# Will this change to a Trainium2 kernel pass its check?

The kernel runs 3 model parts in a row (switch, bloom560, glmedge) on the 8 cores of one Trainium2 chip. It is written with Tile and Bass and kept as a source tree under src/, which a build step joins into one file. The check builds it, runs it in the instruction-level simulator with the race detector on, and compares the outputs with a reference. The source before the change passes.

## The change

~~~diff
--- a/src/bloom560/sections.py
+++ b/src/bloom560/sections.py
@@ -43,7 +43,7 @@
     with section(
         k, "bloom_mlp",
         pe="ps zeros ones brow2 ident y0b got2 wo2 z3 h3t hid2 y1b " + " ".join(f"wd2_{i}" for i in range(8)),
-        act="ps zeros mv2 shift2 z3 h3t gm2f bm2f hid2 cols r3 gate3",
+        act="ps zeros mv2 shift2 z3 h3t gm2f bm2f hid2 cols r3 gate3 g3f w3g w3u",
         dve="g3 g3f w3u",
     ):
         gain = glm_load.load_gain(k)
@@ -63,10 +63,13 @@
         k.pe.wait(nc.sync, k.pe.n)
         glm_load.load_down(k)
         nc.scalar.preload_act_table_set(LN_EXP)
-        glm_mlp.fold(k, loaded, "gate", range(8))
+        fold = glm_mlp.Fold(k, loaded)
+        fold.multiply("gate")
+        fold.multiply("up")
+        fold.add("gate", range(8))
         done = mlp.down(k, gelu, late)
         warm(k, 3, 10)
-        glm_front.scale(k, glm_front.round_rows(k, done))
+        glm_front.scale(k, glm_front.round_rows(k, done, lambda: fold.add("up", range(4))))
         finished(k, k.dve, *"ps st2 mv2 shift2 z3 h3t gm2f bm2f junk3 r3 strip3 w3g z4".split())
-        glm_mlp.fold(k, loaded, "up", range(8))
+        fold.add("up", range(4, 8))
 
--- a/src/glmedge/front.py
+++ b/src/glmedge/front.py
@@ -10,14 +10,16 @@
     pool(g.affine_select(out=a.strip3[:], in_=a.strip3[:], pattern=[[-2, 240]], compare_op=ALU.not_equal, fill=1.0, base=223, channel_multiplier=1))
 def own_rows(k):
     return k.dve(k.nc.vector.tensor_copy(k.a.own3[:], k.a.strip3[:, bass.ds(112 - k.pid * 16, 128)]))
-def round_rows(k, done):
+def round_rows(k, done, beside):
     nc, a, pe, v, s, dve, act = k.nc, k.a, k.pe, k.nc.vector, k.nc.scalar, k.dve, k.act
     (lo, mid), (_, hi) = HALVES
     pe.wait(v, done[0])
     one = dve(v.tensor_copy(a.y1b[:, lo:mid], a.ps[:, lo:mid]))
     finished(k, dve, "y1b")
     dve.wait(v, one)
-    dve.wait(v, dve(mean_square(nc, v, a.junk3[:], a.y1b[:, lo:mid], R, a.r3[:, 0:1])))
+    first = dve(mean_square(nc, v, a.junk3[:], a.y1b[:, lo:mid], R, a.r3[:, 0:1]))
+    beside()
+    dve.wait(v, first)
     pe.wait(s, done[1])
     act.wait(v, act(mean_square(nc, s, a.gate3[:, 0:512], a.ps[:, mid:hi], R, a.r3[:, 1:2])))
     total = dve(v.tensor_scalar(a.r3[:, 0:1], a.r3[:, 0:1], a.r3[:, 1:2], EPS, op0=ALU.add, op1=ALU.add))
--- a/src/glmedge/mlp.py
+++ b/src/glmedge/mlp.py
@@ -1,23 +1,29 @@
 from src.common.arena import BF
 from src.common.kernel import ACTF, ALU
 from src.common.order import finished
+from src.common.stream import landed
 from src.glmedge.config import FT, KT
 BANKS = (0, 1, 2, 7)
-def fold(k, loaded, name, tiles):
-    a, v, dve = k.a, k.nc.vector, k.dve
-    if "g" in loaded:
-        for ticket in loaded.pop("g"):
-            v.wait_ge(*ticket)
-        dve.wait(v, dve(v.tensor_copy(a.g3f[:], a.g3[:])))
-    for ticket in loaded.pop(name, ()):
-        v.wait_ge(*ticket)
-    w = a.w3g if name == "gate" else a.w3u
-    for t in tiles:
-        last = v.tensor_scalar_mul(w[:, 0, t, :], w[:, 0, t, :], a.g3f[:, 0, t : t + 1])
-    dve.wait(v, dve(last))
-    for t in tiles:
-        last = v.scalar_tensor_tensor(w[:, 0, t, :], w[:, 1, t, :], a.g3f[:, 1, t : t + 1], w[:, 0, t, :], op0=ALU.mult, op1=ALU.add)
-    dve(last)
+class Fold:
+    def __init__(self, k, loaded):
+        self.k, self.loaded, self.ticks = k, loaded, {}
+        landed(k.nc.vector, *loaded["g"])
+        self.gain = k.dve(k.nc.vector.tensor_copy(k.a.g3f[:], k.a.g3[:]))
+    def multiply(self, name):
+        k, s = self.k, self.k.nc.scalar
+        k.dve.wait(s, self.gain)
+        landed(s, self.loaded[name][0])
+        w = k.a.w3g if name == "gate" else k.a.w3u
+        self.ticks[name] = [k.act(s.activation(w[:, 0, t, :], w[:, 0, t, :], ACTF.Copy, scale=k.a.g3f[:, 0, t : t + 1])) for t in range(KT)]
+    def add(self, name, tiles):
+        k, v = self.k, self.k.nc.vector
+        if 0 in tiles:
+            landed(v, self.loaded[name][1])
+        w = k.a.w3g if name == "gate" else k.a.w3u
+        for t in tiles:
+            k.act.wait(v, self.ticks[name][t])
+            last = v.scalar_tensor_tensor(w[:, 0, t, :], w[:, 1, t, :], k.a.g3f[:, 1, t : t + 1], w[:, 0, t, :], op0=ALU.mult, op1=ALU.add)
+        k.dve(last)
 def turn(k):
     nc, a, act = k.nc, k.a, k.act
     ticks = []
~~~

## Review

The diff moves the gate and up folding in bloom_mlp from the vector engine to a split between scalar and vector. This look opens src/bloom560/sections.py around both hunks. Which loads, waits and section tiles surround the fold, and what does the variable loaded hold?

~~~text
$ cat -n src/bloom560/sections.py | sed -n '1,78p'
1	from src.bloom560 import attention, front, load, mlp, outproj, prepare
2	from src.common.kernel import ACTF
3	from src.common.norm import LN_EXP
4	from src.common.order import finished, section
5	from src.common.stream import rest
6	from src.common.warm import touch, warm
7	from src.glmedge import front as glm_front
8	from src.glmedge import load as glm_load
9	from src.glmedge import mlp as glm_mlp
10	from src.switch import combine
11	def begin(k):
12	    with section(
13	        k, "bloom_norm",
14	        pe="ps comb back_in ident z2 zeros",
15	        act="ps zeros y0b mv2 z2t",
16	        dve="ps y0b st2 mv2 z2",
17	    ):
18	        touch(k, pe="comb", act="z2t", dve="y0b z2")
19	        k.act.wait(k.nc.scalar, k.act(k.nc.scalar.activation(k.a.y0b[:, 767:768], k.a.zeros[:, 0:1], ACTF.Copy)))
20	        front.norm(k, *combine.combine(k))
21	        finished(k, k.dve, "z2t")
22	def attend(k):
23	    with section(
24	        k, "bloom_attention",
25	        pe="ps ident vrows wraw2 ba2 wext2 bx2 wqkv2 zall2_0 zall2_1 vt2 qa2 qb2 k2 p2 pt2 v2 nat2 zeros",
26	        act="ps zeros bias2 qa2 vt2 v2 s2 negm2 p2 pt2 mix2",
27	        dve="ps cols bias2 qa2 qb2 k2 v2 alibi2 negm2 s2 pt2 rec2 nat2 mix2",
28	        pool="strip3",
29	    ):
30	        glm_front.constants(k)
31	        touch(k, pe="wqkv2", act="qa2 vt2 v2 p2", dve="k2 qb2 s2 mix2")
32	        biases = prepare.biases(k)
33	        warm(k, 3, 10)
34	        rest(k, "z2t")
35	        load.load_up(k, (6,))
36	        k.dve.wait(k.nc.sync, biases)
37	        load.load_up(k, (2, 7))
38	        load.load_row_biases(k)
39	        load.load_down(k, range(4))
40	        attention.attention(k, biases)
41	def feed(k):
42	    nc = k.nc
43	    with section(
44	        k, "bloom_mlp",
45	        pe="ps zeros ones brow2 ident y0b got2 wo2 z3 h3t hid2 y1b " + " ".join(f"wd2_{i}" for i in range(8)),
46	        act="ps zeros mv2 shift2 z3 h3t gm2f bm2f hid2 cols r3 gate3",
47	        dve="g3 g3f w3u",
48	    ):
49	        gain = glm_load.load_gain(k)
50	        touch(k, pe="wo2 wu2_0 wu2_3 wu2_6 wu2_2 wu2_7 wd2_0 wd2_1", act="hid2", dve="z3 h3t")
51	        rest(k, "mix2")
52	        late = load.load_down(k, range(4, 8))
53	        outproj.begin(k)
54	        warm(k, 2, 4)
55	        ticks = outproj.project(k)
56	        k.pe.wait(nc.sync, ticks[-1])
57	        loaded = glm_load.load_gate_up(k) | {"g": gain}
58	        ready = outproj.norm(k, ticks)
59	        glm_front.own_rows(k)
60	        finished(k, k.dve, "own3")
61	        gelu = mlp.up(k, ready)
62	        finished(k, k.pe, *(f"wu2_{i}" for i in range(8)))
63	        k.pe.wait(nc.sync, k.pe.n)
64	        glm_load.load_down(k)
65	        nc.scalar.preload_act_table_set(LN_EXP)
66	        glm_mlp.fold(k, loaded, "gate", range(8))
67	        done = mlp.down(k, gelu, late)
68	        warm(k, 3, 10)
69	        glm_front.scale(k, glm_front.round_rows(k, done))
70	        finished(k, k.dve, *"ps st2 mv2 shift2 z3 h3t gm2f bm2f junk3 r3 strip3 w3g z4".split())
71	        glm_mlp.fold(k, loaded, "up", range(8))
~~~

Lines 43-48 and 57-71 show section bloom_mlp giving tile names per engine, finished naming w3g on dve at line 70, and loaded built from load_gate_up plus gain. This look opens src/common/order.py, imported at line 4. What do section and finished do with those names, and when is a tile released?

~~~text
$ cat -n src/common/order.py | sed -n '1,70p'
1	from contextlib import contextmanager
2	class Counter:
3	    def __init__(self, tc, name, engine):
4	        self.sem, self.engine, self.n = tc.alloc_semaphore(name), engine, 0
5	        self.seen = {}
6	    def __call__(self, ins, by=1):
7	        ins.then_inc(self.sem, by)
8	        self.n += by
9	        return self.n
10	    def wait(self, engine, tick):
11	        if tick > self.seen.get(engine, 0):
12	            engine.wait_ge(self.sem, tick)
13	            self.seen[engine] = tick
14	    def reset(self):
15	        self.n, self.seen = 0, {}
16	def finished(k, counter, *names):
17	    k.early.setdefault((counter.sem, counter.n), []).extend(getattr(k.a, x)[:] for x in names)
18	@contextmanager
19	def section(k, name, **uses):
20	    counters = dict(pe=k.pe, act=k.act, dve=k.dve, pool=k.pool)
21	    for c in counters.values():
22	        c.reset()
23	    k.stream.reset()
24	    k.early, done = {}, {}
25	    with k.tc.tile_critical(name=name, done=done):
26	        yield
27	        for which, names in uses.items():
28	            c = counters[which]
29	            assert c.n, (name, which)
30	            done.setdefault((c.sem, c.n), []).extend(getattr(k.a, x)[:] for x in names.split())
31	        for key, tensors in (*k.early.items(), *k.stream.done.items()):
32	            done.setdefault(key, []).extend(tensors)
~~~

Lines 16-32 of order.py show that finished records a tile at the current count and section adds each listed tile at the counter's final count. Line 57 takes loaded from load_gate_up. Where in the whole of src/ do g3, g3f, w3g, w3u and the gain and gate loads appear?

~~~text
$ grep -rnE '\b(g3|g3f|w3g|w3u)\b|load_gain|load_gate_up|def landed|landed\(|round_rows|glm_mlp' src
src/bloom560/sections.py:9:from src.glmedge import mlp as glm_mlp
src/bloom560/sections.py:47:        dve="g3 g3f w3u",
src/bloom560/sections.py:49:        gain = glm_load.load_gain(k)
src/bloom560/sections.py:57:        loaded = glm_load.load_gate_up(k) | {"g": gain}
src/bloom560/sections.py:66:        glm_mlp.fold(k, loaded, "gate", range(8))
src/bloom560/sections.py:69:        glm_front.scale(k, glm_front.round_rows(k, done))
src/bloom560/sections.py:70:        finished(k, k.dve, *"ps st2 mv2 shift2 z3 h3t gm2f bm2f junk3 r3 strip3 w3g z4".split())
src/bloom560/sections.py:71:        glm_mlp.fold(k, loaded, "up", range(8))
src/switch/sections.py:57:        landed(nc.tensor, got_w[qkv.K])
src/switch/sections.py:59:        landed(nc.tensor, got_w[qkv.Q])
src/switch/sections.py:78:        landed(nc.tensor, got_w[qkv.V])
src/common/stream.py:19:def landed(engine, *tickets):
src/glmedge/sections.py:7:        k, "glm_mlp",
src/glmedge/sections.py:8:        pe="ps w3g w3u x4n x4 own3 y1b hid3 wd3 zeros ident",
src/glmedge/sections.py:13:        touched = touch(k, pe="w3g own3 y1b", act="x4 gate3 part3_0", spare=4)
src/glmedge/mlp.py:11:        dve.wait(v, dve(v.tensor_copy(a.g3f[:], a.g3[:])))
src/glmedge/mlp.py:14:    w = a.w3g if name == "gate" else a.w3u
src/glmedge/mlp.py:16:        last = v.tensor_scalar_mul(w[:, 0, t, :], w[:, 0, t, :], a.g3f[:, 0, t : t + 1])
src/glmedge/mlp.py:19:        last = v.scalar_tensor_tensor(w[:, 0, t, :], w[:, 1, t, :], a.g3f[:, 1, t : t + 1], w[:, 0, t, :], op0=ALU.mult, op1=ALU.add)
src/glmedge/mlp.py:35:    for i, w in enumerate((a.w3g, a.w3u)):
src/glmedge/front.py:13:def round_rows(k, done):
src/glmedge/plan.py:3:    **stack(WO2, ("w3g", [2, 8, 768], BF), ("w3u", [2, 8, 768], BF), end=A0 + 22_016),
src/glmedge/plan.py:12:        ("own3", [128], BF), ("r3", [2], F32), ("g3", [2, 8], BF), ("g3f", [2, 8], F32),
src/glmedge/load.py:1:def load_gain(k):
src/glmedge/load.py:3:    return [st.load(a.g3, a.g3[:, h, :], g[1024 * h : 1024 * h + 1024].rearrange("(p k) -> p k", p=128)) for h in range(2)]
src/glmedge/load.py:4:def load_gate_up(k):
src/glmedge/load.py:6:    for name, tile in (("gate", a.w3g), ("up", a.w3u)):
~~~

The grep answered where the names stand: glmedge/load.py:1-6 names g3, w3g and w3u, and common/stream.py:19 defines landed. This look opens src/glmedge/load.py. How many loads exist per name, in which order do they stand, and does entry 0 of loaded cover w[:, 0] alone and entry 1 cover w[:, 1]?

~~~text
$ cat -n src/glmedge/load.py | sed -n '1,40p'
1	def load_gain(k):
2	    st, a, g = k.stream, k.a, k.ins["glmedge_g_m"]
3	    return [st.load(a.g3, a.g3[:, h, :], g[1024 * h : 1024 * h + 1024].rearrange("(p k) -> p k", p=128)) for h in range(2)]
4	def load_gate_up(k):
5	    st, a, got = k.stream, k.a, {}
6	    for name, tile in (("gate", a.w3g), ("up", a.w3u)):
7	        w = k.ins[f"glmedge_w_{name}"][:, :].rearrange("(h p k) f -> h p k f", h=2, p=128)
8	        got[name] = [st.load(tile, tile[:, h, :, :], w[h, :, :, :]) for h in range(2)]
9	    return got
10	def load_down(k):
11	    w = k.ins["glmedge_w_down"][:, :].rearrange("(k p) f -> p k f", p=128)
12	    for i in range(0, 6, 2):
13	        k.stream.load(k.a.wd3, k.a.wd3[:, i : i + 2, :], w[:, i : i + 2, :])
~~~

The grep pointed to src/common/stream.py:19 for landed, which the changed mlp.py imports and calls with tickets of loaded. This look opens that file from its first line. Which semaphore and count does a ticket hold, can several loads share one semaphore, and does landed wait once for every ticket?

~~~text
$ cat -n src/common/stream.py | sed -n '1,60p'
1	RING = 16
2	class Stream:
3	    def __init__(self, tc):
4	        self.queue = tc.nc.sync
5	        self.ring = [tc.alloc_semaphore(f"load{i}") for i in range(RING)]
6	        self.next, self.counts, self.done = 0, [0] * RING, {}
7	    def reset(self):
8	        self.counts, self.done = [0] * RING, {}
9	    def load(self, tensor, out, in_):
10	        i = self.next
11	        self.next = (i + 1) % RING
12	        sem = self.ring[i]
13	        if self.counts[i]:
14	            self.queue.wait_ge(sem, self.counts[i])
15	        self.queue.dma_start(out=out, in_=in_).then_inc(sem, 16)
16	        self.counts[i] += 16
17	        self.done.setdefault((sem, self.counts[i]), []).append(tensor[:])
18	        return sem, self.counts[i]
19	def landed(engine, *tickets):
20	    for sem, count in tickets:
21	        engine.wait_ge(sem, count)
22	def rest(k, name):
23	    k.stream.load(getattr(k.a, name), k.a.first_column(name)[0:1, :], k.ins["bloom560_b_o"][0:1].unsqueeze(0))
~~~

load.py:4-9 shows two tickets per name, half h each, so that entry 0 covers half 0, and stream.py:1-21 a ring of 16 semaphores with queue waits. The grep showed plan.py:3 placing w3g and w3u at WO2. Which tiles of src/glmedge/plan.py share those bytes, and where do g3f, gate3 and junk3 lie?

~~~text
$ cat -n src/glmedge/plan.py | sed -n '1,40p'
1	from src.common.arena import A0, BF, F32, WO2, WU2, stack
2	PLAN = {
3	    **stack(WO2, ("w3g", [2, 8, 768], BF), ("w3u", [2, 8, 768], BF), end=A0 + 22_016),
4	    **stack(WU2, ("wd3", [6, 2048], BF)),
5	    **stack(A0 + 22_016, ("part3_0", [1024], BF), ("part3_1", [1024], BF), ("parts3_0", [1024], BF), ("parts3_1", [1024], BF)),
6	    **stack(A0 + 22_016, ("z4", [1024], BF)),
7	    **stack(WU2 + 24_576, ("y2all_0", [1024], BF), ("y2all_1", [1024], BF), ("y2_0", [1024], BF), ("y2_1", [1024], BF)),
8	    **stack(A0 + 30_208, ("hid3", [6, 128], BF), ("gate3", [768], F32), ("x4", [8, 128], BF), ("junk3", [512], BF), end=A0 + 38_400),
9	    **stack(A0 + 45_088, ("x4n", [1024], BF)),
10	    **stack(
11	        A0 + 38_400,
12	        ("own3", [128], BF), ("r3", [2], F32), ("g3", [2, 8], BF), ("g3f", [2, 8], F32),
13	        end=A0 + 38_944,
14	    ),
15	    **stack(A0 + 48_160, ("strip3", [240], BF)),
16	}
~~~

plan.py:3-14 shows w3g and w3u alone in one stack ending at A0+22_016, with g3f inside the stack at A0+38_400; other plans' tiles there were not shown. The diff imports landed and uses act counts. This look opens src/glmedge/mlp.py from its head.

~~~text
$ cat -n src/glmedge/mlp.py | sed -n '1,75p'
1	from src.common.arena import BF
2	from src.common.kernel import ACTF, ALU
3	from src.common.order import finished
4	from src.glmedge.config import FT, KT
5	BANKS = (0, 1, 2, 7)
6	def fold(k, loaded, name, tiles):
7	    a, v, dve = k.a, k.nc.vector, k.dve
8	    if "g" in loaded:
9	        for ticket in loaded.pop("g"):
10	            v.wait_ge(*ticket)
11	        dve.wait(v, dve(v.tensor_copy(a.g3f[:], a.g3[:])))
12	    for ticket in loaded.pop(name, ()):
13	        v.wait_ge(*ticket)
14	    w = a.w3g if name == "gate" else a.w3u
15	    for t in tiles:
16	        last = v.tensor_scalar_mul(w[:, 0, t, :], w[:, 0, t, :], a.g3f[:, 0, t : t + 1])
17	    dve.wait(v, dve(last))
18	    for t in tiles:
19	        last = v.scalar_tensor_tensor(w[:, 0, t, :], w[:, 1, t, :], a.g3f[:, 1, t : t + 1], w[:, 0, t, :], op0=ALU.mult, op1=ALU.add)
20	    dve(last)
21	def turn(k):
22	    nc, a, act = k.nc, k.a, k.act
23	    ticks = []
24	    for half, bank in enumerate((5, 6)):
25	        out = a.bank(bank, dtype=BF)[:, 0:512]
26	        for t in range(4):
27	            last = nc.tensor.transpose(out[:, 128 * t : 128 * t + 128], a.x4n[:, 4 * half + t :: KT], a.ident[:])
28	        k.pe.wait(nc.scalar, k.pe(last))
29	        ticks.append(act(nc.scalar.copy(a.x4[:, 4 * half : 4 * half + 4, :], out.rearrange("p (k r) -> p k r", k=4))))
30	    return ticks
31	def gate_up(k, turned, touched):
32	    nc, a, pe, v, s, dve, act = k.nc, k.a, k.pe, k.nc.vector, k.nc.scalar, k.dve, k.act
33	    hid = a.hid3[:].rearrange("p m t -> p (m t)")
34	    ticks = []
35	    for i, w in enumerate((a.w3g, a.w3u)):
36	        for first, n in ((0, 4), (4, 2)):
37	            if first:
38	                k.dve.wait(nc.tensor, touched)
39	            for m in range(first, first + n):
40	                out = a.bank(3 + 2 * i + first // 4)[:, 128 * (m % 4) : 128 * (m % 4) + 128]
41	                for t in range(KT):
42	                    act.wait(nc.tensor, turned[i or t // 4])
43	                    last = nc.tensor.matmul(out, w[:, 0, t, 128 * m : 128 * m + 128], a.x4[:, t, :], start=t == 0, stop=t == KT - 1)
44	            tick = pe(last)
45	            pe.wait(v if i else s, tick)
46	            lo, hi = 128 * first, 128 * (first + n)
47	            if i == 0:
48	                gate = act(s.activation(a.gate3[:, lo:hi], a.bank(3 + first // 4)[:, 0 : hi - lo], ACTF.Silu))
49	            else:
50	                act.wait(v, gate)
51	                ticks.append(dve(v.tensor_tensor(hid[:, lo:hi], a.gate3[:, lo:hi], a.bank(5 + first // 4)[:, 0 : hi - lo], op=ALU.mult)))
52	    return ticks
53	def residual(k):
54	    a = k.a
55	    for n in range(4):
56	        k.nc.tensor.matmul(a.bank(BANKS[n]), a.own3[0:32, :], a.y1b[0:32, 512 * (n % 2) : 512 * (n % 2) + 512], start=True, stop=False)
57	def down(k, hid):
58	    nc, a, pe = k.nc, k.a, k.pe
59	    for n in range(4):
60	        for m in range(FT):
61	            k.dve.wait(nc.tensor, hid[m // 4])
62	            last = nc.tensor.matmul(a.bank(BANKS[n]), a.hid3[:, m, :], a.wd3[:, m, 512 * n : 512 * n + 512], start=False, stop=m == FT - 1)
63	        eng, c, copy = (nc.vector, k.dve, nc.vector.tensor_copy) if n % 2 else (nc.scalar, k.act, nc.scalar.copy)
64	        pe.wait(eng, pe(last))
65	        c(copy((a.part3_1 if n // 2 else a.part3_0)[:, 512 * (n % 2) : 512 * (n % 2) + 512], a.bank(BANKS[n])))
66	        if n == 1:
67	            finished(k, k.act, "part3_0")
68	            finished(k, k.dve, "part3_0")
69	def add_up(k, half):
70	    nc, a, pe = k.nc, k.a, k.pe
71	    parts, y2 = ((a.parts3_0, a.y2_0), (a.parts3_1, a.y2_1))[half]
72	    for n in range(2):
73	        cols, out = slice(512 * n, 512 * n + 512), a.bank(BANKS[2 * half + n])[0:16, :]
74	        tick = pe(nc.tensor.matmul(out, a.same16[:], parts[:, cols], start=True, stop=True))
75	        eng, c, copy = (nc.vector, k.dve, nc.vector.tensor_copy) if n % 2 else (nc.scalar, k.act, nc.scalar.copy)
~~~

Lines 61-67 of sections.py put mlp.up and mlp.down around the gate fold, and the new scalar multiplies stand ahead of mlp.down and round_rows. This look greps src/bloom560/mlp.py for waits and scalar work. Which scalar work follows the multiplies, and what does each engine wait for there?

~~~text
$ grep -rnE '^KT|KT =|KT,|FT =|def |\.wait\(|nc\.scalar|LN_EXP|GELU|act\(|landed|late' src/bloom560/mlp.py
5:def up(k, ready):
6:    nc, a, pe, act, s = k.nc, k.a, k.pe, k.act, k.nc.scalar
11:            act.wait(nc.tensor, ticks[g - 4])
15:                    ready[t][0].wait(nc.tensor, ready[t][1])
18:        pe.wait(s, pe(last))
21:        ticks.append(act(last))
23:def down(k, ticks, late):
29:            k.act.wait(nc.tensor, ticks[m // 4])
30:            if lo == 0 and m % 4 == 0 and m // 4 in late:
31:                nc.tensor.wait_ge(*late[m // 4])
~~~

The grep on bloom560/mlp.py gave PE waits on act ticks in up and down, and scalar work in up, but none in down; other files were not searched. plan.py:3 gives w3g and w3u 8 tiles per half. Order.py:25-32 passes done to tile_critical. Where in lib/concourse is done handled?

~~~text
$ grep -rnE 'def tile_critical|\bdone\b.*(dict|None|items|sem)|critical.*done|done\[|clear_sem|sem_clear' lib/concourse
(library or docs, not printed)
~~~

The grep pointed to lib/concourse/tile_rust.pyi lines 849-854, where tile_critical takes done as a map from semaphore and count to access patterns. This look reads that declaration there. What must done list, when are counters cleared against the last waits, and how do engines wait for listed bytes?

~~~text
$ cat -n lib/concourse/tile_rust.pyi | sed -n '849,915p'
(library or docs, not printed)
~~~

The declaration at tile_rust.pyi:849-855 shows only the parameter's type, so those lines did not show what done must list, how counters are cleared or how engines wait. The docs may state it, and also the rule for Copy with a per-partition scale. What do docs say of done=, and of Copy?

~~~text
$ grep -rnE 'done=|`done`|\bdone\b.*(semaphore|tile|engine)|Copy\b.*scale|scale.*Copy\b|ActivationFunctionType.Copy|act table|ACT_TABLE' docs
(library or docs, not printed)
~~~

The grep pointed to docs/trainium-docs/programming-models/02-tile.md lines 118-160: Tile adds no waits between the instructions of a section's body, and a tile listed under more than one key counts as finished once all those keys are reached. Copy with a scale was not shown and remains open. What are the duties at lines 140-165 for accesses and final counts?

~~~text
$ cat -n docs/trainium-docs/programming-models/02-tile.md | sed -n '134,172p'
(library or docs, not printed)
~~~

Tile's page at lines 140-171 showed that a listed tile is finished when all its keys are reached, that the values must be true, and that the body orders itself. The act additions g3f, w3g and w3u fit the first two. Copy with a scale and the full bodies of the norm and scale code stayed unread. Does the changed kernel pass the check?

## Verdict

1. The multiplies of half 0 move from vector to scalar; vector keeps the adds, and four up adds move into round_rows.
2. Gain: old mlp.py:11 waited on the vector engine. Now scalar waits for the copy's dve tick, and each add waits for its act tick, which follows that wait.
3. Loads: load.py:6-8 gives one ticket per half. Scalar waits for half 0, vector for half 1 at tile 0; the act tick orders vector behind half 0. Tile 0 lies in range(8) and range(4); range(4, 8) follows on the same engine.
4. Counts: stream.py:13-16 makes the queue wait before a semaphore is reused within a section; order.py:10-13 skips a wait when that engine has already waited for an equal or larger tick.
5. Release: scalar now touches g3f, w3g and w3u, and the act list adds them at its final count. Line 70 of sections.py lists w3g after the gate add; w3u and g3f keep dve's final count. The Tile page says all keys must be reached.
6. Deadlock: the gate and up loads are queued at line 57 behind a PE tick from project, ahead of the multiplies; likely nothing there needs later scalar work.
7. Memory: plan.py:3 and 8-14 keep w3g, w3u and g3f apart from gate3, r3 and junk3; the loads, which write first, do not move.
8. Open: Copy with a per-partition scale and the rest of round_rows were unread; both likely hold. The release weighs most and closes.

Forecast: passes.

## The check

~~~text
tile_stack_switch_bloom560_glmedge.py: 40 modules, 1725 lines
Relative error of output 0 in the simulator: 4.140e-03
Relative error of output 1 in the simulator: 6.874e-03
Relative error of output 2 in the simulator: 7.981e-03
1 passed
~~~

## What the pass rests on

The check passed with relative errors from 4.140e-03 to 7.981e-03, so the forecast held, though the pass does not show why. The diff's add waits for the act tick of each tile t. With every tile's wait lowered to tile 0's tick, g3f and the landing of half 0 stay ordered. Does the check then report a race between scalar and vector on w3g?

The wait for ticks[name][t] in Fold.add guards each tile of w[:, 0, t], which the scalar engine writes in multiply and the vector engine then reads and overwrites. Waiting for tile 0 alone still orders the gain and the landing of half 0 ahead of vector, but leaves the gate adds of tiles 1 to 7 unordered with scalar's writes. The kernel should fail with a RaceCondition on w3g, likely at tile 1, with the vector add in mlp.py against the scalar multiply.

~~~diff
--- a/src/glmedge/mlp.py
+++ b/src/glmedge/mlp.py
@@ -21,7 +21,7 @@
             landed(v, self.loaded[name][1])
         w = k.a.w3g if name == "gate" else k.a.w3u
         for t in tiles:
-            k.act.wait(v, self.ticks[name][t])
+            k.act.wait(v, self.ticks[name][0])
             last = v.scalar_tensor_tensor(w[:, 0, t, :], w[:, 1, t, :], k.a.g3f[:, 1, t : t + 1], w[:, 0, t, :], op0=ALU.mult, op1=ALU.add)
         k.dve(last)
 def turn(k):
~~~

~~~text
tile_stack_switch_bloom560_glmedge.py: 40 modules, 1725 lines
E   concourse.bass_interp.WorkerRaceCondition: Worker process crashed during simulation: 1 (exit code 1), 2 (exit code 1), 3 (exit code 1), 4 (exit code 1), 5 (exit code 1), 6 (exit code 1), 7 (exit code 1), 8 (exit code 1)
E   Worker 1 raised bass_rust.RaceCondition: Single-core race (core 0)
E   READ(timed_kernel/w3g_235) without proper synchronization with prior op WRITE(timed_kernel/w3g_235) which is Activation instruction #168, but this READ is only synchronized with Activation instructions through #167.
E   Prior Instruction I-3118 : ACT Activation out=[dt.bfloat16@timed_kernel/w3g_235_set+768:[[12288, 128], [1, 768]]] in=[dt.bfloat16@timed_kernel/w3g_235_set+768:[[12288, 128], [1, 768]], 0, dt.float32@timed_kernel/g3f_255_set+1:[[16, 128], [1, 1]], 0] func=ActivationFunctionType.Copy  update:S[act]++1 layer=timed_kernel
E   Current Instruction I-3137 : DVE TensorScalarPtr out=[dt.bfloat16@timed_kernel/w3g_235_set+768:[[12288, 128], [1, 768]]] in=[dt.bfloat16@timed_kernel/w3g_235_set+6912:[[12288, 128], [1, 768]], dt.float32@timed_kernel/g3f_255_set+9:[[16, 128], [1, 1]], dt.bfloat16@timed_kernel/w3g_235_set+768:[[12288, 128], [1, 768]]] op0=AluOpType.mult reverse0=False op1=AluOpType.add reverse1=False apply_transpose=False is_tensor_scalar_addr=False is_scalar_tensor_tensor=True is_tensor_tensor_scan=False negate_second_output=False  layer=timed_kernel
E   Prior WRITE AP: PhysicalAccessPattern(ap=[[12288, 128], [1, 768]], offset=768, dtype=dt.bfloat16, dynamic_ap_info=None, memref='timed_kernel/w3g_235', memsetref='timed_kernel/w3g_235_set', shape_register=None, bass_ap=None)
E   Current READ AP: PhysicalAccessPattern(ap=[[12288, 128], [1, 768]], offset=768, dtype=dt.bfloat16, dynamic_ap_info=None, memref='timed_kernel/w3g_235', memsetref='timed_kernel/w3g_235_set', shape_register=None, bass_ap=None)
E   Shadow view of prior WRITE:1700
E   Shadow view of current READ:1700
E   Prior Instruction Traceback:
E     File "test_sim_stack_switch_bloom560_glmedge.py", line 1161, in test_tile_stack_switch_bloom560_glmedge
E       _rtest()
E     File "test_sim_stack_switch_bloom560_glmedge.py", line 867, in test_tile_stack_switch_bloom560_glmedge
E       _ret = tile_stack_switch_bloom560_glmedge_kernel(tc, ins, outs)
E     File "src/main.py:29, in tile_stack_switch_bloom560_glmedge_kernel
E       schedule__run(k)
E     File "src/schedule.py:26, in schedule__run
E       bloom560_sections__feed(k)
E     File "src/bloom560/sections.py:67, in bloom560_sections__feed
E       fold.multiply("gate")
E     File "src/glmedge/mlp.py:17, in multiply
E       self.ticks[name] = [k.act(s.activation(w[:, 0, t, :], w[:, 0, t, :], common_kernel__ACTF.Copy, scale=k.a.g3f[:, 0, t : t + 1])) for t in range(glmedge_config__KT)]
E   Current Instruction Traceback:
E     File "test_sim_stack_switch_bloom560_glmedge.py", line 1161, in test_tile_stack_switch_bloom560_glmedge
E       _rtest()
E     File "test_sim_stack_switch_bloom560_glmedge.py", line 867, in test_tile_stack_switch_bloom560_glmedge
E       _ret = tile_stack_switch_bloom560_glmedge_kernel(tc, ins, outs)
E     File "src/main.py:29, in tile_stack_switch_bloom560_glmedge_kernel
E       schedule__run(k)
E     File "src/schedule.py:26, in schedule__run
E       bloom560_sections__feed(k)
E     File "src/bloom560/sections.py:69, in bloom560_sections__feed
E       fold.add("gate", range(8))
E     File "src/glmedge/mlp.py:25, in add
E       last = v.scalar_tensor_tensor(w[:, 0, t, :], w[:, 1, t, :], k.a.g3f[:, 1, t : t + 1], w[:, 0, t, :], op0=common_kernel__ALU.mult, op1=common_kernel__ALU.add)
E   caused by RuntimeError: in instruction I-3137: OpDebugInfo(OpDebugInfoData { op_name: None, tensorizer_id: None, filename: Some("tile_stack_switch_bloom560_glmedge.py"), lineno: Some(871), bass_funcname: Some("glmedge_mlp__Fold.add"), kernel_name: Some("test_tile_stack_switch_bloom560_glmedge:timed_kernel"), 
E   (The other workers' errors are in this exception's `raised`, and on stderr.)
1 failed
~~~

## Why

In src/glmedge/mlp.py, Fold.multiply has the scalar engine scale each tile of w[:, 0, t] in place and keeps an act tick per tile; before each gate add, which reads and overwrites the tile on the vector engine, Fold.add waits for that tile's tick. With the waits in Fold.add lowered to tile 0's tick, the check reported a RaceCondition on w3g at element offset 768, tile 1: the vector read was synchronized with Activation instructions through #167, while the write was #168. The runs do not isolate the same wait on w3u, the load tickets or the added act entries for g3f, w3g and w3u in src/bloom560/sections.py. In both passing versions, each gate add followed a wait for its tile's multiply or for a later multiply on the same engine; the version that waited for tile 0's multiply alone raced at tile 1.

Read before the verdict: src/bloom560/sections.py:1-78, src/common/order.py:1-70, src/glmedge/load.py:1-40, src/common/stream.py:1-60, src/glmedge/plan.py:1-40, src/glmedge/mlp.py:1-75, lib/concourse/tile_rust.pyi:849-915, docs/trainium-docs/programming-models/02-tile.md:134-172.
